# Will this change to a Trainium2 kernel pass its check?

The kernel runs 3 model parts in a row (opt350, modernb, gemma1b) on the 8 cores of one Trainium2 chip. It is written with Tile and Bass and kept as a source tree under src/, which a build step joins into one file. The check builds it, runs it in the instruction-level simulator with the race detector on, and compares the outputs with a reference. The source before the change passes.

## The change

~~~diff
--- a/src/common/arena.py
+++ b/src/common/arena.py
@@ -10,8 +10,8 @@
     "mid": (BASE + 40 * K, 16 * K),
     "eastmid": (BASE + 10 * K, 46 * K),
     "up": (BASE + 56 * K, 32 * K),
-    "down": (BASE + 88 * K, 33536),
-    "west": (BASE + 88 * K + 33536, 83 * K - 33536),
+    "down": (BASE + 88 * K, 27 * K),
+    "west": (BASE + 115 * K, 56 * K),
     "act": (BASE + 171 * K, 36 * K),
 }
 class Arena:
--- a/src/gemma1b/layer.py
+++ b/src/gemma1b/layer.py
@@ -15,7 +15,6 @@
 Gelu = mybir.ActivationFunctionType.Gelu_apprx_tanh
 def begin(cx, g):
     plan.load_gain(cx, g)
-    cx.pool.tick(cx.pool.eng.memset(g.pad, 0.0))
     g.shared = shares(cx, g)
 def keys(cx, g, s, after):
     g.staged[s] = cx.stream.load(*plan.cache(cx, "k", s, g.kst[s][:]), after=after)
@@ -30,6 +29,7 @@
     modernb_plan.load(cx, m, 3, [sent])
     values(cx, g, 1, [t.wo_free])
     g.w.update(cx.stream.run(plan.projections(cx, g, ("wv",)), after=[t.up_free], who=ZERO))
+    plan.mlp_load(cx, g, "wgate", [t.down_free], OTHERS, 0, WITH_MODERNB)
 def clear(cx, g, t):
     cache.clear_values(cx, g, [t.wo_free])
 def attention_weights(cx, g, m, t, sent):
@@ -37,18 +37,23 @@
     g.w.update(cx.stream.run(plan.projections(cx, g, ("wk", "wq")), after=[t.down_free], who=ZERO))
     values(cx, g, 0, g.keys_turned)
     g.w["wo"] = cx.stream.load(*plan.rows(cx, "w_o", g.wo[:]), after=[m.kv_used])
+    plan.mlp_load(cx, g, "wgate", [], OTHERS, WITH_MODERNB)
+WITH_MODERNB = 2
+AHEAD = 5
 def mlp_weights(cx, g, m):
-    for name, after in (("wgate", m.up_free), ("wup", m.up_free), ("wdown", m.picked)):
-        plan.mlp_load(cx, g, name, [after], OTHERS)
+    for who in (ZERO, OTHERS):
+        plan.mlp_load(cx, g, "wup", [m.up_free], who)
+    plan.mlp_load(cx, g, "wdown", [m.picked], OTHERS, 0, AHEAD)
 def small(cx, g):
     cache.clear_new(cx, g)
     g.weighted = factor_weights(cx, g)
     cache.gains(cx, g)
 def tokens(cx, g, m):
     with section(cx, "gemma1b_tokens"):
+        cx.pe.see(*g.w["wgate"])
         projected = project_tokens(cx, g, g.w, m.y1T, [m.picked])
         marks = heads(cx, g, m.y1T, projected)
-        for name in ("wgate", "wup", "wdown"):
+        for name in ("wgate", "wdown"):
             plan.mlp_load(cx, g, name, [marks[0]], ZERO)
 def attention(cx, g):
     with section(cx, "gemma1b_attention"):
@@ -63,7 +68,7 @@
         shifted = att.peak(cx, g, duo, full)
         mix = att.weigh(cx, g, r, duo, shifted, [value, *g.values])
         load_table(cx, Gelu)
-        project(cx, g, g.w, [mix])
+        plan.mlp_load(cx, g, "wdown", [project(cx, g, g.w, [mix])], OTHERS, AHEAD, 8)
         choose(cx, g)
         warm(cx, 12, cx.ring.peek(cx.pe))
 def feed(cx, g):
--- a/src/gemma1b/plan.py
+++ b/src/gemma1b/plan.py
@@ -10,9 +10,8 @@
     t.kT = m.place("g_kT", "east", 0, [128, OWN, 2, BLK, 128])
     t.kst = [m.place(f"g_kst{s}", "eastmid", 17408 + 8704 * s, [128, BLK, E]) for s in range(OWN)]
     t.v = m.place("g_v", "eastmid", 26112, [128, OWN, BLK + 1, E])
-    mlp = lambda lo: cx.down[:, lo:lo + KT * HID].rearrange("p (j c) -> p j c", j=KT)
-    t.wgate, t.wup = mlp(0), mlp(KT * HID)
-    t.pad = cx.down[:, 13824:2 * KT * HID]
+    mlp = lambda tile: tile[:, 0:KT * HID].rearrange("p (j c) -> p j c", j=KT)
+    t.wgate, t.wup = mlp(cx.up), mlp(cx.down)
     t.wdown = cx.low[0:HALF, 0:8 * D].rearrange("p (a n) -> p a n", a=8)
     view = lambda lo, n: cx.up[:, lo:lo + KT * n].rearrange("p (j c) -> p j c", j=KT)
     t.wk, t.wv, t.wq = view(0, E), view(KT * E, E), view(2 * KT * E, 1024)
@@ -98,18 +97,17 @@
         src = cx.ins["gemma1b_g_m2"][q * OUT4:(q + 1) * OUT4].unsqueeze(0).to_broadcast([32, OUT4])
         cx.sp.eng.dma_start(out=t.gain4[32 * q:32 * q + 32, :], in_=src).then_inc(cx.gain_sem, 16)
     t.gain_in = (cx.gain_sem, 64)
-def mlp_load(cx, t, name, after, who):
+def mlp_load(cx, t, name, after, who, lo=0, hi=9):
     tile, src = getattr(t, name), cx.ins[f"gemma1b_w_{name[1:]}"]
     first, n = (FF - ZERO_HID, ZERO_HID) if who == ZERO else ((cx.sp.pid + 6) % 7 * HID, HID)
     if name != "wdown":
-        w = src[:, bass.ds(first, n)].rearrange("(a p) n -> p a n", p=128)
-        parts = [(tile[:, :, 0:n], w)]
+        parts = [(tile[:, lo:hi, 0:n], src[:, bass.ds(first, n)].rearrange("(a p) n -> p a n", p=128)[:, lo:hi, :])]
     else:
         full = n // HALF
-        parts = [(tile[:, 0:full, :], src[bass.ds(first, full * HALF), :].rearrange("(a p) n -> p a n", p=HALF))]
-        if n % HALF:
-            rest = src[first + full * HALF:first + n, :].unsqueeze(1)
-            parts.append((tile[0:n % HALF, full:full + 1, :], rest))
+        w = src[bass.ds(first, full * HALF), :].rearrange("(a p) n -> p a n", p=HALF)
+        parts = [(tile[:, lo:min(hi, full), :], w[:, lo:min(hi, full), :])]
+        if n % HALF and hi > full:
+            parts.append((tile[0:n % HALF, full:full + 1, :], src[first + full * HALF:first + n, :].unsqueeze(1)))
     for dst, w in parts:
         t.w[name] = t.w.get(name, []) + cx.stream.load(dst, w, after, who)
 
--- a/src/modernb/plan.py
+++ b/src/modernb/plan.py
@@ -8,7 +8,7 @@
     t.wv = m.place("m_wv", "west", 9216, [128, KT, D])
     t.wq = m.place("m_wq", "west", 18432, [128, KT, D])
     view = lambda tile, lo, tiles, n: tile[:, lo:lo + tiles * n].rearrange("p (j c) -> p j c", j=tiles)
-    cx.down = m.place("down", "down", 0, [128, 16704])
+    cx.down = m.place("down", "down", 0, [128, 2 * KT * FF])
     cx.low = m.place("low", "west", 27648, [128, (KT + HT) * D])
     t.wo, t.wdown = view(cx.low, 0, KT, D), view(cx.low, KT * D, HT, D)
     t.wgate, t.wup = view(cx.down, 0, KT, FF), view(cx.down, KT * FF, KT, FF)
--- a/src/opt350/layer.py
+++ b/src/opt350/layer.py
@@ -51,7 +51,7 @@
     with section(cx, "opt350_up_own", cx.sp, by_lanes=[t.hidT]):
         cx.pe.see(*t.x1)
         t.hid_own = hidden_own(cx, t, t.w)
-        loads(t.hid_own[-1])
+        loads(t.hid_own[3])
 def peers(cx, t, idle):
     with section(cx, "opt350_peers", by_lanes=[t.hidT]):
         idle()
--- a/src/opt350/project.py
+++ b/src/opt350/project.py
@@ -17,7 +17,8 @@
     for n in (0, 1):
         cut = slice(n * 512, (n + 1) * 512)
         last = pe.eng.matmul(acc[0:OWN, cut], lhsT=cx.ident[0:OWN, 0:OWN], rhs=t.xown[:, cut], start=False, stop=False)
-    return pe.tick(last)
+        mark = mark if n else pe.tick(last)
+    return mark
 def out_projection(cx, t, w, acc):
     pe = cx.pe
     pe.see(w["wo"])
~~~

## Review

The diff moves wgate onto cx.up and wup to the start of cx.down, splits the loads and drops the pad memset. Around the hunks of gemma1b/layer.py: in which order are the weight loads issued, and which waits does each one name before the change?

~~~text
$ cat -n src/gemma1b/layer.py | sed -n '1,80p'
1	from concourse import mybir
2	from src.common.section import section
3	from src.common.ahead import load_table, warm
4	from src.common.stream import OTHERS, ZERO
5	from src.gemma1b import attention as att
6	from src.gemma1b import cache, plan
7	from src.gemma1b.finish import finish, residual
8	from src.gemma1b.heads import heads, new_value
9	from src.gemma1b.heads import project as project_tokens
10	from src.gemma1b.heads import weights as factor_weights
11	from src.gemma1b.mlp import choose, down, hidden, shares
12	from src.gemma1b.project import project
13	from src.modernb import plan as modernb_plan
14	Exp = mybir.ActivationFunctionType.Exp
15	Gelu = mybir.ActivationFunctionType.Gelu_apprx_tanh
16	def begin(cx, g):
17	    plan.load_gain(cx, g)
18	    cx.pool.tick(cx.pool.eng.memset(g.pad, 0.0))
19	    g.shared = shares(cx, g)
20	def keys(cx, g, s, after):
21	    g.staged[s] = cx.stream.load(*plan.cache(cx, "k", s, g.kst[s][:]), after=after)
22	def values(cx, g, s, after=()):
23	    g.values += cx.stream.load(*plan.cache(cx, "v", s, g.v[:, s, 0:17, :]), after=after)
24	def turn_waiting(cx, g):
25	    cache.turn_keys(cx, g, cx.dve)
26	def turn_norming(cx, g):
27	    for _ in range(4):
28	        cache.turn_keys(cx, g, cx.act, cx.act)
29	def key_weights(cx, g, m, t, sent):
30	    modernb_plan.load(cx, m, 3, [sent])
31	    values(cx, g, 1, [t.wo_free])
32	    g.w.update(cx.stream.run(plan.projections(cx, g, ("wv",)), after=[t.up_free], who=ZERO))
33	def clear(cx, g, t):
34	    cache.clear_values(cx, g, [t.wo_free])
35	def attention_weights(cx, g, m, t, sent):
36	    modernb_plan.load(cx, m, 4, [sent])
37	    g.w.update(cx.stream.run(plan.projections(cx, g, ("wk", "wq")), after=[t.down_free], who=ZERO))
38	    values(cx, g, 0, g.keys_turned)
39	    g.w["wo"] = cx.stream.load(*plan.rows(cx, "w_o", g.wo[:]), after=[m.kv_used])
40	def mlp_weights(cx, g, m):
41	    for name, after in (("wgate", m.up_free), ("wup", m.up_free), ("wdown", m.picked)):
42	        plan.mlp_load(cx, g, name, [after], OTHERS)
43	def small(cx, g):
44	    cache.clear_new(cx, g)
45	    g.weighted = factor_weights(cx, g)
46	    cache.gains(cx, g)
47	def tokens(cx, g, m):
48	    with section(cx, "gemma1b_tokens"):
49	        projected = project_tokens(cx, g, g.w, m.y1T, [m.picked])
50	        marks = heads(cx, g, m.y1T, projected)
51	        for name in ("wgate", "wup", "wdown"):
52	            plan.mlp_load(cx, g, name, [marks[0]], ZERO)
53	def attention(cx, g):
54	    with section(cx, "gemma1b_attention"):
55	        load_table(cx, Exp)
56	        q = g.got[:, 0:16].rearrange("p (f h c) -> p f h c", f=2, h=4)
57	        k, v = (g.got[:, at:at + 4].rearrange("p (f c) -> p f c", f=2) for at in (16, 20))
58	        x = g.got[:, 24:36].rearrange("p (j c) -> p j c", j=6)
59	        cx.dve.tick(cx.dve.eng.tensor_copy(g.x[:, 0:6, :], x))
60	        cx.dve.tick(cx.dve.eng.tensor_copy(g.x[:, 6:9, :], x[:, 0:3, :]))
61	        r, duo, full = att.scores(cx, g, q, k, g.keys_turned)
62	        value = new_value(cx, g, v, [])
63	        shifted = att.peak(cx, g, duo, full)
64	        mix = att.weigh(cx, g, r, duo, shifted, [value, *g.values])
65	        load_table(cx, Gelu)
66	        project(cx, g, g.w, [mix])
67	        choose(cx, g)
68	        warm(cx, 12, cx.ring.peek(cx.pe))
69	def feed(cx, g):
70	    with section(cx, "gemma1b_mlp"):
71	        down(cx, g, g.w, [hidden(cx, g, g.w)])
72	        cx.sp.see(g.w["wdown"])
73	def last(cx, g):
74	    with section(cx, "gemma1b_residual"):
75	        rest = residual(cx, g)
76	    with section(cx, "gemma1b_finish"):
77	        finish(cx, g, rest)
~~~

Lines 30 to 42 answer: modernb batch 3 comes first, then values of slot 1 and wv for ZERO, then modernb batch 4, wk and wq for ZERO, values of slot 0 and wo, and the old wgate, wup, wdown loads wait for m.up_free or m.picked. From the gemma1b/plan.py hunk: which tiles lie on cx.up, cx.down and cx.low?

~~~text
$ cat -n src/gemma1b/plan.py | sed -n '1,80p'
1	from types import SimpleNamespace
2	from concourse import bass
3	from src.common.arena import F32
4	from src.common.stream import ZERO
5	from src.gemma1b.config import BLK, D, E, FF, HALF, HID, HID4, KT, OUT4, OWN, TOK, ZERO_HID
6	SMALL = 4608
7	def place(cx):
8	    m = cx.mem
9	    t = SimpleNamespace(w={}, turned_keys=0, keys_turned=[], staged={}, values=[])
10	    t.kT = m.place("g_kT", "east", 0, [128, OWN, 2, BLK, 128])
11	    t.kst = [m.place(f"g_kst{s}", "eastmid", 17408 + 8704 * s, [128, BLK, E]) for s in range(OWN)]
12	    t.v = m.place("g_v", "eastmid", 26112, [128, OWN, BLK + 1, E])
13	    mlp = lambda lo: cx.down[:, lo:lo + KT * HID].rearrange("p (j c) -> p j c", j=KT)
14	    t.wgate, t.wup = mlp(0), mlp(KT * HID)
15	    t.pad = cx.down[:, 13824:2 * KT * HID]
16	    t.wdown = cx.low[0:HALF, 0:8 * D].rearrange("p (a n) -> p a n", a=8)
17	    view = lambda lo, n: cx.up[:, lo:lo + KT * n].rearrange("p (j c) -> p j c", j=KT)
18	    t.wk, t.wv, t.wq = view(0, E), view(KT * E, E), view(2 * KT * E, 1024)
19	    t.wo = m.place("g_wo", "west", 0, [128, 8, D])
20	    t.mine = m.place("g_mine", "west", 50688, [HALF, 2, 4, 32])
21	    t.some = m.place("g_some", "west", 51200, [128, 8], F32)
22	    t.other = m.place("g_other", "west", 51232, [128, 1], F32)
23	    t.gain4 = m.place("g_gain4", "const", 2432, [128, OUT4])
24	    at = SMALL
25	    def small(name, shape, dtype=F32):
26	        nonlocal at
27	        size = (4 if dtype is F32 else 2)
28	        for n in shape[1:]:
29	            size *= n
30	        out = m.place(f"g_{name}", "act", at, shape, dtype)
31	        at += -(-size // 32) * 32
32	        return out
33	    bf = cx.ones.dtype
34	    t.pack = small("pack", [128, 8, 36], bf)
35	    t.got = small("got", [128, 36], bf)
36	    t.xq = small("xq", [128, KT, TOK], bf)
37	    t.xsq = small("xsq", [128, KT, TOK])
38	    t.xsum = small("xsum", [128, TOK])
39	    t.xsum6 = small("xsum6", [128, 6, TOK])
40	    t.part6 = small("part6", [128, 6, TOK])
41	    t.parts6 = small("parts6", [96, 3])
42	    t.ms6 = small("ms6", [96, 1])
43	    t.rstd6 = small("rstd6", [96, 1])
44	    t.diag6 = small("diag6", [96, 96])
45	    t.sq6 = small("sq6", [128, 6, 2, TOK])
46	    t.gain = small("gain", [128, 4, KT])
47	    t.gqk = small("gqk", [128, 5, 2])
48	    t.tail = small("tail", [1, 128], bf)
49	    t.x = small("x", [128, KT, OWN])
50	    t.xg1 = small("xg1", [128, KT, OWN])
51	    t.sq = small("sq", [128, KT, OWN])
52	    t.part2 = small("part2", [128, OWN], bf)
53	    t.ms2 = small("ms2", [128, OWN])
54	    t.rstd2 = small("rstd2", [128, OWN])
55	    t.vraw = small("vraw", [128, 2, TOK])
56	    t.qk = small("qk", [128, 5, 2, TOK])
57	    t.turn = small("turn", [128, 5, 2, TOK])
58	    t.turned = small("turned", [128, 5, 2, TOK])
59	    t.peak = small("peak", [128, 8])
60	    t.top = small("top", [8, 1])
61	    t.tops = small("tops", [8, OWN, BLK + 1, 4])
62	    t.pT = small("pT", [128, OWN, BLK + 1, 4], bf)
63	    t.sums = small("sums", [128, 8])
64	    t.rsum = small("rsum", [128, 8])
65	    t.mixT = small("mixT", [128, 8, OWN], bf)
66	    t.y = small("y", [128, KT, OWN])
67	    t.x2 = small("x2", [128, KT, OWN])
68	    t.x2all = small("x2all", [128, 8, KT, OWN])
69	    t.sq2 = small("sq2", [128, 8, KT, OWN])
70	    t.xg = small("xg", [128, KT, 32], bf)
71	    t.part4 = small("part4", [128, 32])
72	    t.high = small("high", [128, KT, 32], bf)
73	    t.low = small("low", [128, KT, 32], bf)
74	    t.ms4 = small("ms4", [128, 1])
75	    t.rstd4 = small("rstd4", [128, 1])
76	    t.sumsq = small("sumsq", [128, 1])
77	    t.gelu = small("gelu", [128, HID4], bf)
78	    t.hid = small("hid", [128, HID4], bf)
79	    t.hidT = small("hidT", [HALF, 2, 128], bf)
80	    t.part_out = small("part_out", [128, OUT4], bf)
~~~

Lines 10 to 19 show old wgate and wup side by side on cx.down, wk, wv and wq on cx.up, and wdown on cx.low; sizes in numbers and mlp_load past line 80 are not shown. One hazard is wgate against the readers of cx.up. From the names cx.up, up_free, down_free and picked in the diff: where are they set and used?

~~~text
$ grep -rnE 'cx\.up\b|cx\.down\b|cx\.low\b|up_free|down_free|wo_free|\.picked|hid_own|mlp_weights|key_weights|attention_weights|g\.pad' src
src/opt350/layer.py:42:        t.wo_free = marks[-1]
src/opt350/layer.py:53:        t.hid_own = hidden_own(cx, t, t.w)
src/opt350/layer.py:54:        loads(t.hid_own[-1])
src/opt350/layer.py:60:        t.up_free = cx.pe.last()
src/opt350/layer.py:68:        early, t.down_free = down(cx, t, t.w, acc, t.hid_own)
src/opt350/plan.py:14:    cx.up = m.place("up", "up", 0, [128, 16 * K])
src/opt350/plan.py:15:    t.wup = cx.up[:, 0:8 * K].rearrange("p (j c) -> p j c", j=KT)
src/opt350/plan.py:16:    t.wdown = cx.up[:, 8 * K:16 * K].rearrange("p (j c) -> p j c", j=HT)
src/gemma1b/layer.py:18:    cx.pool.tick(cx.pool.eng.memset(g.pad, 0.0))
src/gemma1b/layer.py:29:def key_weights(cx, g, m, t, sent):
src/gemma1b/layer.py:31:    values(cx, g, 1, [t.wo_free])
src/gemma1b/layer.py:32:    g.w.update(cx.stream.run(plan.projections(cx, g, ("wv",)), after=[t.up_free], who=ZERO))
src/gemma1b/layer.py:34:    cache.clear_values(cx, g, [t.wo_free])
src/gemma1b/layer.py:35:def attention_weights(cx, g, m, t, sent):
src/gemma1b/layer.py:37:    g.w.update(cx.stream.run(plan.projections(cx, g, ("wk", "wq")), after=[t.down_free], who=ZERO))
src/gemma1b/layer.py:40:def mlp_weights(cx, g, m):
src/gemma1b/layer.py:41:    for name, after in (("wgate", m.up_free), ("wup", m.up_free), ("wdown", m.picked)):
src/gemma1b/layer.py:49:        projected = project_tokens(cx, g, g.w, m.y1T, [m.picked])
src/gemma1b/plan.py:13:    mlp = lambda lo: cx.down[:, lo:lo + KT * HID].rearrange("p (j c) -> p j c", j=KT)
src/gemma1b/plan.py:15:    t.pad = cx.down[:, 13824:2 * KT * HID]
src/gemma1b/plan.py:16:    t.wdown = cx.low[0:HALF, 0:8 * D].rearrange("p (a n) -> p a n", a=8)
src/gemma1b/plan.py:17:    view = lambda lo, n: cx.up[:, lo:lo + KT * n].rearrange("p (j c) -> p j c", j=KT)
src/modernb/layer.py:71:        m.up_free = cx.pe.last()
src/modernb/layer.py:72:        m.picked = mlp.down(cx, m, m.w, acc, hid)
src/modernb/mlp.py:41:    cx.act.see(t.picked)
src/modernb/plan.py:11:    cx.down = m.place("down", "down", 0, [128, 16704])
src/modernb/plan.py:12:    cx.low = m.place("low", "west", 27648, [128, (KT + HT) * D])
src/modernb/plan.py:13:    t.wo, t.wdown = view(cx.low, 0, KT, D), view(cx.low, KT * D, HT, D)
src/modernb/plan.py:14:    t.wgate, t.wup = view(cx.down, 0, KT, FF), view(cx.down, KT * FF, KT, FF)
src/schedule.py:47:        opt.up_own(cx, t, lambda sent: (gemma.keys(cx, g, 0, [sent, t.east_free]), gemma.keys(cx, g, 1, [t.wo_free]),
src/schedule.py:58:        opt.down_own(cx, t, lambda sent: gemma.key_weights(cx, g, m, t, sent), lambda: gemma.turn_waiting(cx, g),
src/schedule.py:61:    modernb.queries(cx, m, lambda sent: gemma.attention_weights(cx, g, m, t, sent))
src/schedule.py:68:        modernb.feed(cx, m, acc, lambda: gemma.small(cx, g), lambda: gemma.mlp_weights(cx, g, m))
~~~

The size numbers are still open, and the loads in the diff go through cx.stream; line 4 of gemma1b/layer.py takes OTHERS and ZERO from src.common.stream. How do load and run there pick a queue and semaphore, apply the after waits and treat ZERO and OTHERS?

~~~text
$ cat -n src/common/stream.py | sed -n '1,80p'
1	RING = 16
2	FULL = (7 << 18, 1 << 18)
3	START = (6 << 18, 1 << 19)
4	RUN = 8192
5	ZERO, OTHERS = ("zero",), ("others",)
6	ALL = ZERO + OTHERS
7	def cuts(n, parts):
8	    at = [n * i // parts for i in range(parts + 1)]
9	    return list(zip(at, at[1:]))
10	class Stream:
11	    def __init__(self, tc, lane):
12	        self.lane = lane
13	        self.ring = [tc.alloc_semaphore(f"stream{i}") for i in range(RING)]
14	        self.used = [()] * RING
15	        self.count = 0
16	        self.flying = []
17	        self.limit, self.size = START
18	    def load(self, dst, src, after=(), who=ALL):
19	        self.lane.see(*after)
20	        if dst.shape[0] > 16 and dst.shape[0] % 16:
21	            even = dst.shape[0] - dst.shape[0] % 16
22	            return [mark for cut in (slice(0, even), slice(even, dst.shape[0])) for mark in self.load(dst[cut], src[cut], (), who)]
23	        if len(dst.shape) == 2:
24	            return [self.piece(dst, src, 2 * dst.shape[0] * dst.shape[1], who)]
25	        rows, tiles, width = dst.shape
26	        marks = []
27	        for left, right in cuts(width, -(-2 * width // RUN)):
28	            size = 2 * rows * tiles * (right - left)
29	            for lo, hi in cuts(tiles, min(-(-size // self.size), tiles)):
30	                piece = (dst[:, lo:hi, left:right], src[:, lo:hi, left:right])
31	                marks.append(self.piece(*piece, size * (hi - lo) // tiles, who))
32	        return marks
33	    def piece(self, dst, src, size, who=ALL):
34	        turn, slot = divmod(self.count, RING)
35	        sem = self.ring[slot]
36	        self.lane.see(*self.used[slot])
37	        self.flying = [x for x in self.flying if x[0] not in self.used[slot]]
38	        while any(sum(n for _, n, cores in self.flying if core in cores) + size > self.limit for core in who):
39	            mark = next(mark for mark, _, cores in self.flying if set(cores) & set(who))
40	            self.lane.see(mark)
41	            self.flying = [x for x in self.flying if x[0] != mark]
42	        cond = None if who == ALL else self.lane.pid == 0 if who == ZERO else self.lane.pid != 0
43	        self.lane.eng.dma_start(out=dst, in_=src, cond=cond, max_dma_last_dim=RUN).then_inc(sem, 16)
44	        self.count += 1
45	        mark = (sem, 16 * (turn + 1))
46	        self.used[slot] = (mark,)
47	        self.flying.append((mark, size, who))
48	        return mark
49	    def run(self, loads, after=(), who=ALL):
50	        return {name: self.load(dst, src, after, who) for name, (dst, src) in loads.items()}
~~~

The grep shows cx.up as opt350's wup and wdown, each 8K columns, and layer.py:60 and 68 setting t.up_free and t.down_free; stream.py shows ring reuse after a seen mark and conditional pieces. Around the opt350 hunk: is t.down_free set before key_weights runs, and what does loads(t.hid_own[-1]) order?

~~~text
$ cat -n src/opt350/layer.py | sed -n '24,84p'
24	    dve = cx.dve
25	    dve.tick(dve.eng.memset(t.shift[:], 0.0))
26	    t.ones = dve.tick(dve.eng.memset(t.v[:, :, :, 64:65], 1.0))
27	def heads(cx, t):
28	    attention(cx, t)
29	def open_project(cx, t):
30	    t.open = cx.ring.take(cx.pe)
31	    mark = open_projection(cx, t, t.w, t.open[1])
32	    warm(cx, 5, cx.ring.peek(cx.pe))
33	    return mark
34	def spread_gains(cx, t, spare):
35	    warm(cx, 2, cx.ring.take(cx.pe, spare)[1])
36	    spread_rows(cx, t)
37	    warm(cx, 4, cx.duos[spare])
38	def project(cx, t):
39	    with section(cx, "opt350_project"):
40	        r, acc = t.open
41	        marks = out_projection(cx, t, t.w, acc)
42	        t.wo_free = marks[-1]
43	        warm(cx, 9, cx.side.take(cx.pe))
44	        open_down(cx, t, cx.side.duo, t.w)
45	        s, duo = cx.ring.take(cx.pe)
46	        t.x1 = first_norm(cx, t, acc, marks, duo)
47	        warm(cx, 5, cx.ring.peek(cx.pe))
48	        cx.ring.give(r, t.scaled[0], t.scaled[1])
49	        cx.ring.give(s, *t.x1)
50	def up_own(cx, t, loads):
51	    with section(cx, "opt350_up_own", cx.sp, by_lanes=[t.hidT]):
52	        cx.pe.see(*t.x1)
53	        t.hid_own = hidden_own(cx, t, t.w)
54	        loads(t.hid_own[-1])
55	def peers(cx, t, idle):
56	    with section(cx, "opt350_peers", by_lanes=[t.hidT]):
57	        idle()
58	        own_base(cx, t, cx.duos[3])
59	        t.hid_peers = hidden_peers(cx, t)
60	        t.up_free = cx.pe.last()
61	        down_turned(cx, t, t.w, 0, t.hid_peers)
62	def peers_rest(cx, t):
63	    with section(cx, "opt350_peers_rest", by_lanes=[t.hidT]):
64	        down_turned(cx, t, t.w, 1, t.hid_peers)
65	def down_own(cx, t, loads, waiting, norming):
66	    acc = cx.duos[3]
67	    with section(cx, "opt350_down_own", by_lanes=[t.hidT, t.y0], apart=[cx.act]):
68	        early, t.down_free = down(cx, t, t.w, acc, t.hid_own)
69	        loads(early)
70	        waiting()
71	        marks = add_peers(cx, t, acc)
72	        norming()
73	        warm(cx, 8)
74	        second_norm(cx, t, acc, marks)
75	def rest(cx, t):
76	    norm_rest(cx, t)
~~~

The earlier grep shows schedule.py:47, 58, 61 and 68 passing keys, key_weights, attention_weights and mlp_weights as callbacks. In which program order do these calls and their neighbours stand, and where do begin and tokens fall?

~~~text
$ cat -n src/schedule.py | sed -n '25,84p'
25	    t, m, g = opt_plan.place(cx), modernb_plan.place(cx), gemma_plan.place(cx)
26	    y0_in, y0_slots = gathered(cx, "y0_in", 96, 1024)
27	    y1_in, y1_slots = gathered(cx, "y1_in", 48, 768)
28	    acc = cx.duos[3]
29	    flat = lambda x: x[:, :, :].rearrange("p a c -> p (a c)")
30	    with exchange.alltoall(cx, t.heads[:], t.mixT[:], "R p (S c) -> S p R c") as heads:
31	        with section(cx, "opt350_heads"):
32	            opt.begin(cx, t, lambda: modernb.tables(cx, m))
33	            modernb.begin(cx, m)
34	            build_consts32(cx)
35	            gemma.begin(cx, g)
36	            opt.heads(cx, t)
37	        heads.send()
38	        heads.finish()
39	    tokens = [[flat(t.x1P[:, d, 4 * h:4 * h + 4, :]) for d in range(3)] for h in (0, 1)]
40	    sums = [[flat(x) for x in half] for half in t.part_in]
41	    with exchange.four(cx, tokens[0] + tokens[1] + sums[0] + sums[1], 2) as peers:
42	        modernb.constants(cx, m, lambda: opt.open_project(cx, t), lambda spare: opt.spread_gains(cx, t, spare), lambda sent: (
43	            t.w.update(cx.stream.run(opt_plan.down_loads(cx, t, 1), [sent])), modernb.weights(cx, m, 1, [])))
44	        opt.project(cx, t)
45	        for h in (0, 1):
46	            peers.send(tokens[h], [flat(t.x1T[:, 4 * h:4 * h + 4, :])] * 3)
47	        opt.up_own(cx, t, lambda sent: (gemma.keys(cx, g, 0, [sent, t.east_free]), gemma.keys(cx, g, 1, [t.wo_free]),
48	                                        modernb.weights(cx, m, 2, [])))
49	        opt.peers(cx, t, lambda: gemma.clear(cx, g, t))
50	        peers.send(sums[0], [flat(x) for x in t.part_out[0]])
51	        opt.peers_rest(cx, t)
52	        peers.send(sums[1], [flat(x) for x in t.part_out[1]])
53	        modernb.slots(cx, m)
54	    pieces = lambda x: [flat(x[:, 6 * h:6 * h + 6, :]) for h in (0, 1)]
55	    links = {-2: ([flat(m.kv[0])], [flat(m.last)]), -1: (pieces(m.kv[1]), pieces(m.mine)),
56	             1: (pieces(m.kv[2]), pieces(m.mine)), 2: ([flat(m.kv[3])], [flat(m.first)])}
57	    with exchange.neighbours(cx, links):
58	        opt.down_own(cx, t, lambda sent: gemma.key_weights(cx, g, m, t, sent), lambda: gemma.turn_waiting(cx, g),
59	                     lambda: gemma.turn_norming(cx, g))
60	        modernb.keys(cx, m, t.y0, t.y0_marks, lambda: opt.rest(cx, t))
61	    modernb.queries(cx, m, lambda sent: gemma.attention_weights(cx, g, m, t, sent))
62	    with exchange.long(cx, [y0_slots, y1_slots]) as rows:
63	        modernb.windows(cx, m, acc)
64	        rows.send(0, t.y0[:])
65	    modernb.attention(cx, m, acc)
66	    with exchange.gather(cx, g.x2all[:].rearrange("p r j c -> p r (j c)"), g.x2[:].rearrange("p j c -> p (j c)"),
67	                         "R p c -> S p R c") as x2:
68	        modernb.feed(cx, m, acc, lambda: gemma.small(cx, g), lambda: gemma.mlp_weights(cx, g, m))
69	    with exchange.from_zero(cx, g.got[:], [g.pack[:, r, :] for r in range(8)]):
70	        gemma.tokens(cx, g, m)
71	    modernb.out(cx, m, acc)
72	    gemma.attention(cx, g)
73	    x2.send()
74	    rows.send(1, m.y1[:])
75	    x2.finish()
76	    quarter = [slice(288 * q, 288 * q + 288) for q in range(4)]
77	    with exchange.to_zero(cx, [[g.parts[16 * r:16 * r + 16, cut] for cut in quarter] for r in range(1, 8)],
78	                          [g.part_out[32 * q:32 * q + 16, :] for q in range(4)], rows):
79	        gemma.feed(cx, g)
80	    store(cx, outs[0], t.y0, y0_in, 96)
81	    store(cx, outs[1], m.y1, y1_in, 48)
82	    gemma.last(cx, g)
83	    for q, cut in enumerate(quarter):
84	        (nc.sync, nc.scalar)[q % 2].dma_start(out=outs[2][:, cut], in_=g.y2[32 * q:32 * q + 16, :])
~~~

Beyond the order of calls, tokens waits on marks[0] from heads, imported from src.gemma1b.heads. On which cores does project read cx.up's wk, wv and wq?

~~~text
$ cat -n src/gemma1b/heads.py | sed -n '1,75p'
1	from concourse import mybir
2	from src.common.consts import column
3	from src.common.matmul import standing
4	from src.gemma1b.config import BLK, D, E, EPS, OWN, TOK
5	ALU = mybir.AluOpType
6	X = mybir.AxisListType.X
7	Square = mybir.ActivationFunctionType.Square
8	N = 6 * TOK
9	def weights(cx, t):
10	    pool = cx.pool
11	    for i, (v, qk) in enumerate(((0.0, 1.0 / E), (1.0 / D, EPS / D), (EPS, EPS * EPS))):
12	        pool.do(pool.eng.memset(t.parts6[0:N, i:i + 1], qk))
13	        pool.do(pool.eng.memset(t.parts6[0:TOK, i:i + 1], v))
14	    return pool.last()
15	def project(cx, t, w, y1T, ready):
16	    pe, dve, ring = cx.pe, cx.dve, cx.ring
17	    dve.see(t.weighted, *ready)
18	    gain = lambda lo, hi: t.gain[:, 0, lo:hi].unsqueeze(2).to_broadcast([128, hi - lo, TOK])
19	    dve.tick(dve.eng.tensor_tensor(t.xq[:, 0:6, :], y1T[:], gain(0, 6), ALU.mult))
20	    pe.see(dve.tick(dve.eng.tensor_tensor(t.xq[:, 6:9, :], y1T[:, 0:3, :], gain(6, 9), ALU.mult)))
21	    r, duo = ring.take(pe)
22	    col = 0
23	    for name, tiles in (("wv", 2), ("wq", 8), ("wk", 2)):
24	        pe.see(w[name])
25	        full = standing(cx, duo[:, col:], getattr(t, name), t.xq, tiles, TOK)
26	        col += tiles * TOK
27	    dve.tick(dve.eng.tensor_tensor(t.xsq[:, 0:6, :], y1T[:], y1T[:], ALU.mult))
28	    dve.do(dve.eng.tensor_tensor(t.xsq[:, 6:9, :], y1T[:, 0:3, :], y1T[:, 0:3, :], ALU.mult))
29	    dve.do(dve.eng.tensor_reduce(t.xsum[:], t.xsq[:].rearrange("p j c -> p c j"), X, ALU.add))
30	    summed = dve.tick(dve.eng.tensor_copy(t.xsum6[:], t.xsum[:].unsqueeze(1).to_broadcast([128, 6, TOK])))
31	    return r, duo, full, summed
32	def heads(cx, t, y1T, projected):
33	    pe, act, dve, pool, ring = cx.pe, cx.act, cx.dve, cx.pool, cx.ring
34	    r, duo, full, summed = projected
35	    raw = duo[:, 0:2 * N].rearrange("p (h f c) -> p h f c", h=6, f=2)
36	    act.see(full)
37	    squared = act.tick(act.eng.activation(t.sq6[:], raw, Square))
38	    by_core = lambda x: x.rearrange("p a (r c) -> p a r c", r=8)
39	    x = t.pack[:, :, 24:36].rearrange("p r (j c) -> p j r c", j=6)
40	    read = act.tick(act.eng.copy(t.vraw[:], raw[:, 0]))
41	    copied = act.tick(act.eng.copy(x, by_core(y1T[:])))
42	    s, cells = ring.take(pe)
43	    pe.see(summed)
44	    dve.see(pe.tick(pe.eng.matmul(cells[0:N, 0:1], lhsT=t.xsum6[:].rearrange("p h c -> p (h c)"), rhs=cx.ones32[:, 0:1],
45	                                  start=True, stop=True)))
46	    dve.tick(dve.eng.tensor_scalar(t.ms6[:], cells[0:N, 0:1], t.parts6[0:N, 1:2], t.parts6[0:N, 2:3], op0=ALU.mult, op1=ALU.add))
47	    dve.see(squared)
48	    part = dve.tick(dve.eng.tensor_reduce(t.part6[:], t.sq6[:].rearrange("p h f c -> p h c f"), X, ALU.add))
49	    dve.see(read)
50	    qk = raw[:, 1:6]
51	    gain = t.gqk[:].unsqueeze(3).to_broadcast([128, 5, 2, TOK])
52	    dve.do(dve.eng.tensor_tensor(t.qk[:], qk, gain, ALU.mult))
53	    pe.see(part)
54	    sums = pe.tick(pe.eng.matmul(cells[0:N, 512:513], lhsT=t.part6[:].rearrange("p h c -> p (h c)"), rhs=cx.ones32[:, 0:1],
55	                                 start=True, stop=True))
56	    dve.see(sums)
57	    pool.see(dve.tick(dve.eng.tensor_scalar(t.ms6[:], cells[0:N, 512:513], t.parts6[0:N, 0:1], t.ms6[:], op0=ALU.mult, op1=ALU.add)))
58	    factor = pool.tick(pool.eng.tensor_tensor(t.rstd6[:], t.ms6[:], cx.mhalf[0:N, 0:1], ALU.pow))
59	    dve.do(dve.eng.tensor_scalar_mul(t.turn[:], t.qk[:], column(cx, "gemma1b_sin")))
60	    cos = column(cx, "gemma1b_cos")
61	    dve.tick(dve.eng.scalar_tensor_tensor(t.turned[:, :, 0, :], t.qk[:, :, 0, :], cos, t.turn[:, :, 1, :],
62	                                          op0=ALU.mult, op1=ALU.subtract))
63	    dve.tick(dve.eng.scalar_tensor_tensor(t.turned[:, :, 1, :], t.qk[:, :, 1, :], cos, t.turn[:, :, 0, :],
64	                                          op0=ALU.mult, op1=ALU.add))
65	    dve.see(factor)
66	    pe.see(dve.tick(dve.eng.tensor_scalar_mul(t.diag6[:], cx.ident32[0:N, 0:N], t.rstd6[:, 0:1])))
67	    dve.see(pe.tick(pe.eng.matmul(cells[:, 0:N], lhsT=cx.ones32[0:N, :], rhs=t.diag6[:], start=True, stop=True)))
68	    wide = by_core(cells[:, 0:N].rearrange("p (h c) -> p h c", h=6))
69	    for f in (0, 1):
70	        out = t.pack[:, :, 8 * f:8 * f + 8].rearrange("p r (h c) -> p h r c", h=4)
71	        dve.tick(dve.eng.tensor_tensor(out, by_core(t.turned[:, 0:4, f, :]), wide[:, 1:5], ALU.mult))
72	    last = []
73	    dve.see(copied)
74	    for at, src, h in ((16, t.turned[:, 4, :, :], 5), (20, t.vraw, 0)):
75	        out = t.pack[:, :, at:at + 4].rearrange("p r (f c) -> p f r c", f=2)
~~~

marks[0] stays unseen past line 75. heads.py:23-25 runs wv, wq and wk on PE with no core test; down_own (lines 68-69) sets down_free before key_weights; the keys callback at schedule.py:47-48 hangs on hid_own. From the arena.py hunk: which tiles lie in each region, and at what offsets?

~~~text
$ grep -rnE '\.place\(|BASE \+|^[A-Z_0-9, ]+ = .*[0-9]|east_free' src
src/opt350/config.py:1:D, TOK, HEADS, E, FF = 1024, 768, 16, 64, 4096
src/opt350/config.py:2:CORES = 8
src/opt350/config.py:4:KT = D // 128
src/opt350/config.py:5:BLK = TOK // 128
src/opt350/config.py:6:HID = FF // 4
src/opt350/config.py:7:HT = HID // 128
src/opt350/config.py:8:EPS = 1e-5
src/opt350/config.py:9:SCALE = 0.125
src/opt350/plan.py:8:    t.x = m.place("o_x", "east", 0, [128, BLK, D])
src/opt350/plan.py:9:    t.xT = m.place("o_xT", "east", 12 * K, [128, KT, TOK])
src/opt350/plan.py:10:    t.wq = m.place("o_wq", "east", 24 * K, [128, KT, 128])
src/opt350/plan.py:11:    t.wk = m.place("o_wk", "east", 26 * K, [128, KT, 128])
src/opt350/plan.py:12:    t.wv = m.place("o_wv", "east", 28 * K, [128, KT, 128])
src/opt350/plan.py:13:    t.wo = m.place("o_wo", "mid", 0, [128, KT, D])
src/opt350/plan.py:14:    cx.up = m.place("up", "up", 0, [128, 16 * K])
src/opt350/plan.py:17:    t.qT = m.place("o_qT", "act", 0, [128, TOK])
src/opt350/plan.py:18:    t.kT = m.place("o_kT", "act", 1536, [128, TOK])
src/opt350/plan.py:19:    t.v = m.place("o_v", "act", 3072, [128, BLK, 2, 65])
src/opt350/plan.py:20:    t.pT = m.place("o_pT", "act", 4672, [128, 2, 2688])
src/opt350/plan.py:21:    t.peak = m.place("o_peak", "act", 15424, [128, 16], F32)
src/opt350/plan.py:22:    t.shift = m.place("o_shift", "act", 15488, [128, BLK, 128])
src/opt350/plan.py:23:    t.aug = m.place("o_aug", "act", 17024, [128, TOK])
src/opt350/plan.py:24:    t.mix = m.place("o_mix", "act", 18560, [128, BLK, 2, 64])
src/opt350/plan.py:25:    t.rsum = m.place("o_rsum", "act", 20096, [128, BLK, 2], F32)
src/opt350/plan.py:26:    t.mixT = m.place("o_mixT", "act", 20160, [128, TOK])
src/opt350/plan.py:27:    t.mask_s = m.place("o_mask_s", "act", 28 * K, [128, 2, 128])
src/opt350/plan.py:28:    t.mask_t = m.place("o_mask_t", "act", 28 * K + 512, [128, 2, 128])
src/opt350/plan.py:29:    t.pick = m.place("o_pick", "act", 29 * K, [128, 2, 128])
src/opt350/plan.py:30:    t.gm = m.place("o_gm", "const", 3072, [OWN + 1, 2, D])
src/opt350/plan.py:31:    t.gmrow = m.place("o_gmrow", "west", 27 * K, [65, D])
src/opt350/plan.py:32:    t.heads = m.place("o_heads", "act", 21696, [128, KT, OWN])
src/opt350/plan.py:33:    t.xown = m.place("o_xown", "west", 29 * K, [OWN, D])
src/opt350/plan.py:34:    t.xn = m.place("o_xn", "act", 0, [OWN, D])
src/opt350/plan.py:35:    t.x1T = m.place("o_x1T", "act", 2 * K, [128, KT, OWN])
src/opt350/plan.py:36:    t.x1P = m.place("o_x1P", "act", 3584, [128, 3, KT, OWN])
src/opt350/plan.py:37:    t.hidT = m.place("o_hidT", "act", 8448, [128, HT, 4 * OWN])
src/opt350/plan.py:38:    t.x1g = m.place("o_x1g", "act", 8448, [128, 5, OWN], F32)
src/opt350/plan.py:39:    t.y0 = m.place("o_y0", "eastmid", 44544, [OWN, D])
src/opt350/plan.py:40:    t.part_out = [[m.place(f"o_part_out{h}{d}", "act", 17408 + 768 * (3 * h + d), [128, 4, OWN]) for d in range(3)]
src/opt350/plan.py:42:    t.part_in = [[m.place(f"o_part_in{h}{d}", "act", 23552 + 768 * (3 * h + d), [128, 4, OWN]) for d in range(3)]
(165 lines in all)
~~~

Besides the placements, the callback runs modernb.weights(cx, m, 2, []). From the modernb/plan.py hunk: which tiles does each load group fill?

~~~text
$ cat -n src/modernb/plan.py | sed -n '1,78p'
1	from types import SimpleNamespace
2	from src.common.arena import F32
3	from src.modernb.config import D, EDGE, FF, HALF, HT, KT, OWN, WIN
4	def place(cx):
5	    m = cx.mem
6	    t = SimpleNamespace(w={})
7	    t.wk = m.place("m_wk", "west", 0, [128, KT, D])
8	    t.wv = m.place("m_wv", "west", 9216, [128, KT, D])
9	    t.wq = m.place("m_wq", "west", 18432, [128, KT, D])
10	    view = lambda tile, lo, tiles, n: tile[:, lo:lo + tiles * n].rearrange("p (j c) -> p j c", j=tiles)
11	    cx.down = m.place("down", "down", 0, [128, 16704])
12	    cx.low = m.place("low", "west", 27648, [128, (KT + HT) * D])
13	    t.wo, t.wdown = view(cx.low, 0, KT, D), view(cx.low, KT * D, HT, D)
14	    t.wgate, t.wup = view(cx.down, 0, KT, FF), view(cx.down, KT * FF, KT, FF)
15	    t.mask = m.place("m_mask", "const", 7488, [128, WIN])
16	    t.maskT = m.place("m_maskT", "const", 7840, [HALF, 2, OWN])
17	    t.sel = m.place("m_sel", "const", 8032, [12, KT, HALF])
18	    t.cosT = m.place("m_cosT", "const", 9088, [128, OWN], F32)
19	    t.sinT = m.place("m_sinT", "const", 9280, [128, OWN], F32)
20	    t.rot = m.place("m_rot", "const", 9472, [128, 128])
21	    t.sign = m.place("m_sign", "const", 9728, [128, 1], F32)
22	    t.kv = [m.place(f"m_kv{i}", "act", 17408 + 1280 * i, [128, 2 * KT, (EDGE, OWN, OWN, EDGE)[i]]) for i in range(4)]
23	    t.first = m.place("m_first", "act", 15360, [128, 2 * KT, EDGE])
24	    t.last = m.place("m_last", "act", 15872, [128, 2 * KT, EDGE])
25	    t.h = m.place("m_h", "act", 0, [96, D])
26	    t.hT = m.place("m_hT", "act", 1536, [128, KT, OWN])
27	    t.kb = m.place("m_kb", "act", 2112, [128, KT, OWN])
28	    t.k1 = m.place("m_k1", "act", 2688, [128, KT, OWN], F32)
29	    t.k2 = m.place("m_k2", "act", 3840, [128, KT, OWN], F32)
30	    t.qb = m.place("m_qb", "act", 4992, [128, KT, OWN])
31	    t.q1 = m.place("m_q1", "act", 5568, [128, KT, OWN], F32)
32	    t.q2 = m.place("m_q2", "act", 6720, [128, KT, OWN], F32)
33	    t.mine = m.place("m_mine", "act", 7936, [128, 2 * KT, OWN])
34	    t.qT = m.place("m_qT", "act", 9088, [128, KT, OWN])
35	    t.win = m.place("m_win", "act", 9728, [128, 2 * KT, WIN])
36	    t.turns = m.place("m_turns", "act", 34880, [16, 2, 3, 128])
37	    t.turnrows = m.place("m_turnrows", "act", 36416, [16, 2, 96])
38	    t.v = m.place("m_v", "act", 31 * 1024, [HALF, 2, 12, 65])
39	    t.pT = m.place("m_pT", "act", 22528, [HALF, 12 * 96 + 64])
40	    t.mix = m.place("m_mix", "act", 24960, [128, KT, 64])
41	    t.mixT = m.place("m_mixT", "act", 25728, [128, KT, OWN])
42	    t.neg = m.place("m_neg", "act", 14080, [128, KT], F32)
43	    t.shift = m.place("m_shift", "act", 14112, [128, KT, 2])
44	    t.aug = m.place("m_aug", "act", 27712, [12, 2, KT, OWN])
45	    t.rsum = m.place("m_rsum", "act", 14080, [128, KT], F32)
46	    t.xT = m.place("m_xT", "act", 26752, [128, KT, OWN])
47	    t.c = m.place("m_c", "act", 25216, [128, KT, OWN], F32)
48	    t.cg = m.place("m_cg", "act", 3840, [128, KT, OWN], F32)
49	    t.vb = m.place("m_vb", "act", 2112, [128, KT, OWN])
50	    t.sqb = m.place("m_sqb", "act", 2688, [128, KT, OWN])
51	    t.ms = m.place("m_ms", "act", 27328, [OWN, 1], F32)
52	    t.rstd = m.place("m_rstd", "act", 27360, [OWN, 1], F32)
53	    t.diag = m.place("m_diag", "act", 27392, [OWN, OWN], F32)
54	    t.h2T = m.place("m_h2T", "act", 28576, [128, KT, OWN])
55	    t.gelu = m.place("m_gelu", "act", 27712, [128, HT, OWN])
56	    t.hidT = m.place("m_hidT", "act", 0, [128, HT, OWN])
57	    t.y1 = m.place("m_y1", "act", 1024, [OWN, D])
58	    t.y1T = m.place("m_y1T", "act", 2560, [128, KT, 16])
59	    t.yT = m.place("m_yT", "act", 29152, [128, KT, OWN])
60	    m.expose(*t.kv, t.first, t.last, t.mine, t.y1)
61	    return t
62	BATCHES = ((("wk", 0, 3),), (("wk", 3, 6), ("wv", 0, 6), ("wq", 0, 2)), (("wq", 2, 6), ("wgate", 0, 4)),
63	           (("wgate", 4, 6), ("wup", 0, 6)), (("wo", 0, 6), ("wdown", 0, 9),))
64	def load(cx, t, batch, after=()):
65	    for name, lo, hi in BATCHES[batch]:
66	        src = cx.ins[f"modernb_w_{name[1:]}"][:, :].rearrange("(j p) n -> p j n", p=128)
67	        t.w[name] = t.w.get(name, []) + cx.stream.load(getattr(t, name)[:, lo:hi, :], src[:, lo:hi, :], after)
68	        after = ()
~~~

BATCHES puts wq 2:6 and wgate 0:4 in batch 2, wk 3:6, wv and wq 0:2 in batch 1; the placement list was cut at 40 lines, so whether one uses down or west beyond 27K and 56K stays open. From the opt350/project.py hunk: what does the function with the new mark read?

~~~text
$ cat -n src/opt350/project.py | sed -n '1,60p'
1	from concourse import mybir
2	from src.common.consts import column, columns
3	from src.common.norm import Stats, row_stats, scale_rows
4	from src.common.turn import affine_out, turn_rows
5	from src.opt350.config import EPS, KT, OWN
6	ALU = mybir.AluOpType
7	def add_row(cx, t, acc, i, ready):
8	    pe = cx.pe
9	    pe.see(*ready)
10	    for n in (0, 1):
11	        cut = slice(n * 512, (n + 1) * 512)
12	        pe.eng.matmul(acc[0:OWN, cut], lhsT=cx.ones[OWN:OWN + 1, 0:OWN], rhs=t.gm[OWN:OWN + 1, i, cut], start=True, stop=False)
13	def open_projection(cx, t, w, acc):
14	    pe = cx.pe
15	    add_row(cx, t, acc, 0, [w["rows0"], cx.marks["ones"]])
16	    pe.see(w["xown"])
17	    for n in (0, 1):
18	        cut = slice(n * 512, (n + 1) * 512)
19	        last = pe.eng.matmul(acc[0:OWN, cut], lhsT=cx.ident[0:OWN, 0:OWN], rhs=t.xown[:, cut], start=False, stop=False)
20	    return pe.tick(last)
21	def out_projection(cx, t, w, acc):
22	    pe = cx.pe
23	    pe.see(w["wo"])
24	    marks = []
25	    for n in (0, 1):
26	        cut = slice(n * 512, (n + 1) * 512)
27	        for s in range(KT):
28	            last = pe.eng.matmul(acc[0:OWN, cut], lhsT=t.heads[:, s, :], rhs=t.wo[:, s, cut], start=False, stop=s == KT - 1)
29	        marks.append(pe.tick(last))
30	    return marks
31	def first_norm(cx, t, acc, marks, duo):
32	    st = Stats(cx.stat, OWN, 2)
33	    halves = [acc[0:OWN, 0:512], acc[0:OWN, 512:1024]]
34	    rstd, off = row_stats(cx, st, list(zip(halves, marks)), EPS)
35	    a = scale_rows(cx.act, cx, t.xn[:, 0:512], halves[0], st, [off])
36	    b = scale_rows(cx.dve, cx, t.xn[:, 512:1024], halves[1], st, [rstd])
37	    t.scaled = (a, b)
38	    banks = [duo[:, 0:5 * OWN], duo[:, 512:512 + 3 * OWN]]
39	    full = [turn_rows(cx, banks[i], lambda j: t.xn[:, (5 * i + j) * 128:(5 * i + j + 1) * 128], (5, 3)[i], OWN,
40	                      cx.ident[0:OWN, 0:OWN], [a, b]) for i in (0, 1)]
41	    cx.act.see(full[1])
42	    out = [affine_out(cx.act, cx, t.x1T[:, 5 + j, :], banks[1][:, j * OWN:(j + 1) * OWN], column(cx, "opt350_g_a", 5 + j),
43	                      column(cx, "opt350_b_a", 5 + j)) for j in range(3)]
44	    wide = lambda name, lo, hi: columns(cx, name)[:, lo:hi].unsqueeze(2).to_broadcast([128, hi - lo, OWN])
45	    src = banks[0].rearrange("p (j c) -> p j c", j=5)
46	    cx.dve.see(full[0])
47	    read = cx.dve.tick(cx.dve.eng.tensor_tensor(t.x1g[:], src, wide("opt350_g_a", 0, 5), ALU.mult))
48	    for lane, lo, hi in ((cx.pool, 3, 5), (cx.dve, 0, 3)):
49	        lane.see(read)
50	        out.append(lane.tick(lane.eng.tensor_tensor(t.x1T[:, lo:hi, :], t.x1g[:, lo:hi, :], wide("opt350_b_a", lo, hi), ALU.add)))
51	    return out
~~~

The cut list leaves open which other tiles lie in west or down; from the gemma1b/plan.py hunk: where do gemma1b's project, hidden and down return, and where do they wait for wdown?

~~~text
$ grep -rnE '"west"|"down"|(w\[|t\.)"?(wgate|wup|wdown)|opt350_down_own|gemma1b/.*return|^ *return .*(mark|last|tick|done)|def (hidden_own|project|heads|choose|last|see|weights)\(' src
src/opt350/mix.py:15:    return pe.tick(last)
src/opt350/mix.py:23:    return dve.tick(dve.eng.tensor_tensor(t.mix[:, rows, :, :], src[:, :, :, 0:64], scale, ALU.mult))
src/opt350/mix.py:32:    return act.tick(act.eng.activation(t.mixT[:, cut], bank, Identity, bias=column(cx, "opt350_b_v"), scale=1.0))
src/opt350/layer.py:27:def heads(cx, t):
src/opt350/layer.py:33:    return mark
src/opt350/layer.py:38:def project(cx, t):
src/opt350/layer.py:67:    with section(cx, "opt350_down_own", by_lanes=[t.hidT, t.y0], apart=[cx.act]):
src/opt350/causal.py:12:    return pool.last()
src/opt350/causal.py:21:    return last
src/opt350/project.py:20:    return pe.tick(last)
src/opt350/project.py:30:    return marks
src/opt350/plan.py:15:    t.wup = cx.up[:, 0:8 * K].rearrange("p (j c) -> p j c", j=KT)
src/opt350/plan.py:16:    t.wdown = cx.up[:, 8 * K:16 * K].rearrange("p (j c) -> p j c", j=HT)
src/opt350/plan.py:31:    t.gmrow = m.place("o_gmrow", "west", 27 * K, [65, D])
src/opt350/plan.py:33:    t.xown = m.place("o_xown", "west", 29 * K, [OWN, D])
src/opt350/plan.py:68:    return {f"wup{c}": (t.wup[:, :, c * 512:(c + 1) * 512], w[:, :, c * 512:(c + 1) * 512]) for c in range(lo, hi)}
src/opt350/plan.py:71:    return {f"wdown{c}": (t.wdown[:, c * 4:(c + 1) * 4, :], w[:, c * 4:(c + 1) * 4, :])}
src/opt350/ffn.py:10:        return lane.tick(lane.eng.activation(t.hidT[:, hid, cols], src, Relu, bias=bias, scale=1.0))
src/opt350/ffn.py:11:    return lane.tick(lane.eng.tensor_scalar(t.hidT[:, hid, cols], src, bias, 0.0, op0=ALU.add, op1=ALU.max))
src/opt350/ffn.py:12:def hidden_own(cx, t, w):
src/opt350/ffn.py:21:                last = pe.eng.matmul(out, lhsT=t.wup[:, j, hid * 128:(hid + 1) * 128], rhs=t.x1T[:, j, :], start=j == 0,
src/opt350/ffn.py:26:    return marks
src/opt350/ffn.py:38:                    last = pe.eng.matmul(out, lhsT=t.wup[:, j, hid * 128:(hid + 1) * 128], rhs=t.x1P[:, :, j, :],
src/opt350/ffn.py:46:    return marks
src/opt350/ffn.py:54:            last = pe.eng.matmul(acc[0:OWN, cut], lhsT=t.hidT[:, m, 0:OWN], rhs=t.wdown[:, m, cut], start=False, stop=False)
src/opt350/ffn.py:57:    return early, pe.tick(last)
src/opt350/ffn.py:68:                last = pe.eng.matmul(out, lhsT=t.wdown[:, m, c * 128:(c + 1) * 128], rhs=t.hidT[:, m, OWN:4 * OWN],
src/opt350/ffn.py:94:    return marks
src/gemma1b/layer.py:72:        cx.sp.see(g.w["wdown"])
src/gemma1b/layer.py:73:def last(cx, g):
src/gemma1b/mlp.py:13:    return dve.tick(dve.eng.tensor_tensor(tokens(t.xg), t.x2all[:], gain, ALU.mult))
src/gemma1b/mlp.py:21:    return pool.tick(pool.eng.tensor_tensor(t.rstd4[:], t.ms4[:], cx.mhalf[:, 0:1], ALU.pow))
src/gemma1b/mlp.py:29:def choose(cx, t):
src/gemma1b/mlp.py:65:    return mark
src/gemma1b/mlp.py:68:    pe.see(w["wdown"], *ready)
src/gemma1b/mlp.py:73:                                 rhs=t.wdown[:, a, q * OUT4:(q + 1) * OUT4], start=a == 0, stop=a == 7)
src/gemma1b/mlp.py:77:    return mark
src/gemma1b/project.py:8:def project(cx, t, w, ready):
src/gemma1b/project.py:25:    return mark
src/gemma1b/rms.py:11:        return dve.tick(dve.eng.tensor_reduce(part, folded, X, ALU.add))
(107 lines in all)
~~~

Rows "west" and "down" past 40 hits stay unseen; open_projection's return is the second xown matmul. Hits at ffn.py:26, gemma1b/project.py:25 and mlp.py:65-77 lack their bodies. Which waits use the hidden_own marks, and which weight waits does PE have?

~~~text
$ grep -rnE '^ +return (marks|last|mark|early|\[|copied)|marks\.append|last\.append|pe\.see\(.*w[.\[]|^ +mark = |marks = \[|for hid in|for (i|half|pair|q|a|f|m), .* in|cx\.place_late' src
src/opt350/layer.py:31:    mark = open_projection(cx, t, t.w, t.open[1])
src/opt350/layer.py:33:    return mark
src/opt350/causal.py:21:    return last
src/opt350/project.py:16:    pe.see(w["xown"])
src/opt350/project.py:23:    pe.see(w["wo"])
src/opt350/project.py:24:    marks = []
src/opt350/project.py:29:        marks.append(pe.tick(last))
src/opt350/project.py:30:    return marks
src/opt350/ffn.py:15:    marks = []
src/opt350/ffn.py:17:        pe.see(w[f"wup{bank}"])
src/opt350/ffn.py:26:    return marks
src/opt350/ffn.py:29:    marks = []
src/opt350/ffn.py:43:                    marks.append(relu(cx, t, lane, hid, slice(OWN, 4 * OWN), out))
src/opt350/ffn.py:46:    return marks
src/opt350/ffn.py:53:                pe.see(ready[m], w[f"wdown{m // 4}"])
src/opt350/ffn.py:57:    return early, pe.tick(last)
src/opt350/ffn.py:67:                pe.see(ready[m], w[f"wdown{m // 4}"])
src/opt350/ffn.py:73:                mark = lane.tick(copy(t.part_out[h][d][:, g + bank, :], out[:, d * OWN:(d + 1) * OWN]))
src/opt350/ffn.py:86:    marks = []
src/opt350/ffn.py:93:        marks.append(pe.tick(last))
src/opt350/ffn.py:94:    return marks
src/opt350/scores.py:29:    for i, at, w, col in spans:
src/opt350/scores.py:31:        mark = t.peaks[col] = dve.tick(dve.eng.tensor_reduce(t.peak[:, col:col + 2], src, X, ALU.max, negate=True))
src/opt350/scores.py:44:    pe.see(t.low[i], *side.credit)
src/opt350/second_norm.py:6:    for i, duo, lane in ((0, spare, cx.act), (1, cx.side.take(pe), cx.dve)):
src/opt350/second_norm.py:7:        pe.see(t.w[f"gm{i}"])
src/opt350/second_norm.py:14:        mark = lane.tick(copy(t.gm[0:OWN, i, :], duo[0:OWN, :]))
src/opt350/second_norm.py:24:    t.y0_marks = [features(cx, t, 512, 768, cx.pool), features(cx, t, 0, 512)][::-1]
src/opt350/qkv.py:9:    marks = []
src/opt350/qkv.py:10:    for half, lane in ((0, dve), (1, act)):
src/opt350/qkv.py:19:        marks.append(lane.tick(lane.eng.tensor_copy(cut, src) if lane is dve else lane.eng.copy(cut, src)))
src/gemma1b/mlp.py:37:    mark = sum_squares(cx, t.x2all[:], t.sq2[:], t.sq2[:].rearrange("p r j c -> p r c j"),
src/gemma1b/mlp.py:43:        pe.see(w[name])
src/gemma1b/mlp.py:45:            for q, rows in QUARTERS:
src/gemma1b/mlp.py:62:    mark = dve.tick(dve.eng.tensor_tensor(t.hidT[:].rearrange("p c q -> p (c q)"), bank, t.mine[:].rearrange("p c q t -> p (c q t)"),
src/gemma1b/mlp.py:65:    return mark
src/gemma1b/mlp.py:68:    pe.see(w["wdown"], *ready)
src/gemma1b/mlp.py:71:        for q, rows in QUARTERS:
src/gemma1b/mlp.py:75:    mark = dve.tick(dve.eng.tensor_copy(t.part_out[:], duo[:, 0:OUT4]))
src/gemma1b/mlp.py:77:    return mark
(114 lines in all)
~~~

ffn.py:53 indexes the hidden_own marks by m with m // 4 choosing wdown, so index 3 likely exists; mlp.py:43 and 68 give PE's waits for hidden and down. The body of gemma1b's project, the return of heads, and other tiles in west or down past the cut, were not shown. Does the changed kernel pass the check?

## Verdict

1. The change moves wgate to cx.up and wup to the start of cx.down, loads wgate of OTHERS earlier and in two parts, cuts wdown of OTHERS in two, shrinks down, and weakens two marks.
2. opt350 owned cx.up (opt350/plan.py:14-16). wgate tiles 0:2 wait for t.down_free, set at opt350/layer.py:68 before line 69 calls key_weights. The later after=[] load follows on the same in-order lane (stream.py:19).
3. PE reads wv, wq and wk on each core (heads.py:23-25), over wgate on OTHERS. The weightiest risk is this overlap; the added cx.pe.see on wgate orders it. On ZERO the wgate load waits for marks[0]; its making was not seen, but it likely comes after the reads. Whether it does stays open.
4. wup on cx.down waits for m.up_free on both sets of cores. Its 8352 columns, like wgate's, lie in tiles filled by earlier loads, so the pad memset is likely unneeded.
5. low ends at 27648 + 23040 = 50688, where g_mine starts, inside 56K. Further west or down tiles stayed unseen: open, low weight.
6. hid_own[3]: batch 2 fills m_wq and wgate in west and down (modernb/plan.py:62), not hidden_own's wup; key loads keep east_free and wo_free.
7. open_projection's earlier mark likely gates loads to cx.up and to west 4608 to 21504, away from xown at 29K. Its other users were not read: open.
8. wdown pieces 0:5 and 5:8 cover 0:8; mlp.py:68 waits for the list. No firing hazard was found.

Forecast: passes.

## The check

~~~text
tile_stack_opt350_modernb_gemma1b.py: 49 modules, 2360 lines
Relative error of output 0 in the simulator: 3.932e-03
Relative error of output 1 in the simulator: 6.187e-03
Relative error of output 2 in the simulator: 8.826e-03
1 passed
~~~

## What the pass rests on

The run passed with output errors 3.932e-03, 6.187e-03 and 8.826e-03, so the verdict holds, without showing which wait carries it. The wait of PE on wgate in tokens is the one added before project_tokens, which runs heads.py:23-25. Does the check fail once that wait alone is gone?

The added cx.pe.see(*g.w["wgate"]) makes PE wait, before project_tokens, for the DMA writes of wgate into cx.up on cores 1 to 7. There PE still runs the wv, wq and wk matmuls of heads.py:23-25, which read cx.up from column 0 to 13824, over wgate's 8352 columns. Without the wait, none of the waits that heads.py:20-24 names is for the marks of the wgate pieces, so the race detector should report a DMA write against a PE read of tile up.

~~~diff
--- a/src/gemma1b/layer.py
+++ b/src/gemma1b/layer.py
@@ -50,7 +50,6 @@
     cache.gains(cx, g)
 def tokens(cx, g, m):
     with section(cx, "gemma1b_tokens"):
-        cx.pe.see(*g.w["wgate"])
         projected = project_tokens(cx, g, g.w, m.y1T, [m.picked])
         marks = heads(cx, g, m.y1T, projected)
         for name in ("wgate", "wdown"):
~~~

The build likely succeeds and the race detector stops a worker other than worker 1 with a RaceCondition between the wgate load and a PE matmul reading tile up.

~~~text
tile_stack_opt350_modernb_gemma1b.py: 49 modules, 2359 lines
E   concourse.bass_interp.WorkerRaceCondition: Worker process crashed during simulation: 2 (exit code 1), 3 (exit code 1), 4 (exit code 1), 7 (exit code 1), 8 (exit code 1)
E   Worker 2 raised bass_rust.RaceCondition: Single-core race (core 1)
E   READ(timed_kernel/up_110) without proper synchronization with prior op WRITE(timed_kernel/up_110) that updates stream10 to 128, but this READ only waited on stream10 >= 96. The prior op is SDMA packets on HWDGE queue of SP (qSPDynamicHW) engines 0,1,2,3,4,5,6,7,8,9,10,11,12,13,14,15 (#123 on engine 0).
E   Prior Instruction I-7696 :  SP DMACopy out=[dt.bfloat16@timed_kernel/up_110_set+1856:[[16384, 128], [1, 928]], R64[SP_bcreg0_lo:SP_bcreg0_hi]] in=[dt.bfloat16@gemma1b_w_gate_set:R[SP_tmp_20544][[6912, 128], [1, 928]], R64[SP_bcreg0_lo:SP_bcreg0_hi]] queue=qSPDynamicHW mode=Copy oob_is_err=False cce_op=AluOpType.bypass single_packet=False ant_dge_precooked=True  update:S[stream10]+=16 layer=timed_kernel
E   Current Instruction I-9245 :  PE Matmult wait:S[stream2]>=96 out=[dt.float32@duo1_set:[[1024, 128], [1, 16]]] in=[dt.bfloat16@timed_kernel/g_xq_211_set:[[144, 128], [1, 16]], dt.bfloat16@timed_kernel/up_110_set+2304:[[16384, 128], [1, 128]]] start_tensor_calc=True stop_tensor_calc=False tile_size=(128, 128) tile_position=(0, 0)  layer=timed_kernel
E   Prior WRITE AP: PhysicalAccessPattern(ap=[[16384, 128], [1, 928]], offset=1856, dtype=dt.bfloat16, dynamic_ap_info=None, memref='timed_kernel/up_110', memsetref='timed_kernel/up_110_set', shape_register=None, bass_ap=None)
E   Current READ AP: PhysicalAccessPattern(ap=[[16384, 128], [1, 128]], offset=2304, dtype=dt.bfloat16, dynamic_ap_info=None, memref='timed_kernel/up_110', memsetref='timed_kernel/up_110_set', shape_register=None, bass_ap=None)
E   Shadow view of prior WRITE:1264
E   Shadow view of current READ:716
E   Prior Instruction Traceback:
E     File "test_sim_stack_opt350_modernb_gemma1b.py", line 1161, in test_tile_stack_opt350_modernb_gemma1b
E       _rtest()
E     File "test_sim_stack_opt350_modernb_gemma1b.py", line 867, in test_tile_stack_opt350_modernb_gemma1b
E       _ret = tile_stack_opt350_modernb_gemma1b_kernel(tc, ins, outs)
E     File "src/main.py:8, in tile_stack_opt350_modernb_gemma1b_kernel
E       schedule__run(tc, ins, outs)
E     File "src/schedule.py:61, in schedule__run
E       modernb_layer__queries(cx, m, lambda sent: gemma1b_layer__attention_weights(cx, g, m, t, sent))
E     File "src/modernb/layer.py:43, in modernb_layer__queries
E       loads(m.q_used)
E     File "src/schedule.py:61, in <lambda>
E       modernb_layer__queries(cx, m, lambda sent: gemma1b_layer__attention_weights(cx, g, m, t, sent))
E     File "src/gemma1b/layer.py:40, in gemma1b_layer__attention_weights
E       gemma1b_plan__mlp_load(cx, g, "wgate", [], common_stream__OTHERS, gemma1b_layer__WITH_MODERNB)
E     File "src/gemma1b/plan.py:112, in gemma1b_plan__mlp_load
E       t.w[name] = t.w.get(name, []) + cx.stream.load(dst, w, after, who)
E     File "src/common/stream.py:31, in load
E       marks.append(self.piece(*piece, size * (hi - lo) // tiles, who))
E     File "src/common/stream.py:43, in piece
E       self.lane.eng.dma_start(out=dst, in_=src, cond=cond, max_dma_last_dim=common_stream__RUN).then_inc(sem, 16)
E   Current Instruction Traceback:
E     File "test_sim_stack_opt350_modernb_gemma1b.py", line 1161, in test_tile_stack_opt350_modernb_gemma1b
E       _rtest()
E     File "test_sim_stack_opt350_modernb_gemma1b.py", line 867, in test_tile_stack_opt350_modernb_gemma1b
E       _ret = tile_stack_opt350_modernb_gemma1b_kernel(tc, ins, outs)
E     File "src/main.py:8, in tile_stack_opt350_modernb_gemma1b_kernel
E       schedule__run(tc, ins, outs)
E     File "src/schedule.py:70, in schedule__run
E       gemma1b_layer__tokens(cx, g, m)
E     File "src/gemma1b/layer.py:53, in gemma1b_layer__tokens
...
E     File "src/common/matmul.py:7, in common_matmul__standing
E       last = pe.eng.matmul(out[:, i * n:(i + 1) * n], lhsT=w[:, j, at:at + 128], rhs=x[:, j], start=j == 0,
E   caused by RuntimeError: in instruction I-9245: OpDebugInfo(OpDebugInfoData { op_name: None, tensorizer_id: None, filename: Some("tile_stack_opt350_modernb_gemma1b.py"), lineno: Some(703), bass_funcname: Some("common_matmul__standing"), kernel_name: Some("test_tile_stack_opt350_modernb_gemma1b:timed_kernel"), 
E   (The other workers' errors are in this exception's `raised`, and on stderr.)
1 failed
~~~

## Why

The change puts wgate on cx.up (src/gemma1b/plan.py) and loads it for OTHERS on the queue of SP, while in src/gemma1b/heads.py:23-25 PE still reads wv, wq and wk from that tile. The added cx.pe.see(*g.w["wgate"]) in tokens of src/gemma1b/layer.py orders those reads after the loads. With it the check passed; with that line alone removed, worker 2 raised RaceCondition: a Matmult reading up at offset 2304 had waited for stream10 >= 96, while the wgate write at offset 1856 brought it to 128. The runs do not isolate the other parts of the change, such as hid_own[3] or the earlier xown mark.

In these runs, PE reads of cx.up held when PE had waited for the latest load into the bytes read, and raced when it had waited for an earlier count.

Read before the verdict: src/gemma1b/layer.py:1-80, src/gemma1b/plan.py:1-80, src/common/stream.py:1-80, src/opt350/layer.py:24-84, src/schedule.py:25-84, src/gemma1b/heads.py:1-75, src/modernb/plan.py:1-78, src/opt350/project.py:1-60.
